# Will this change to a Trainium2 kernel pass its check?

The kernel runs 3 model parts in a row (vith, stable3, phimoe) on the 8 cores of one Trainium2 chip. It is written with Tile and Bass and kept as a source tree under src/, which a build step joins into one file. The check builds it, runs it in the instruction-level simulator with the race detector on, and compares the outputs with a reference. The source before the change passes.

## The change

~~~diff
--- a/src/phimoe/finish.py
+++ b/src/phimoe/finish.py
@@ -1,8 +1,7 @@
 from src.common.exchange import GAIN, push, to_first
 from src.common.types import OP
 from src.phimoe.config import ROWS
-def send_input(k, after_a):
-    k.pool.wait_ge(k.s.a_free, after_a)
+def send_input(k):
     for h in range(2):
         dst, src = k.t.res[:, :, h * 128 : h * 128 + 128], k.t.y1[ROWS, h * 1024 : h * 1024 + 1024]
         push(k, dst, src, k.s.r_res, k.s.t_y, rearrange="R (i p) (S n) -> S (R p) i n", sizes={"i": 2, "S": 8})
--- a/src/phimoe/norm.py
+++ b/src/phimoe/norm.py
@@ -4,11 +4,11 @@
 def give_credit(k, after_a):
     k.pool.wait_ge(k.s.a_full, after_a)
     credit(k, k.s.cr3)
+def part(k, n, quarters):
+    return norm.part(k, n, k.t.y1[ROWS, :2048], ROWS, 2048, quarters)
 def root(k, n, after_a):
-    for c in range(4):
-        k.dve.wait_ge(k.s.a_free, after_a[c // 2])
-        last = norm.part(k, n, k.t.y1[ROWS, :2048], ROWS, 2048, [c])
-    norm.root(k, n, ROWS, last)
+    k.dve.wait_ge(k.s.a_free, after_a)
+    norm.root(k, n, ROWS, part(k, n, range(2, 4)))
 def send(k, n):
     for sem in (k.s.t_p1, k.s.t_p2):
         k.dve.wait_ge(sem, 2 * SENT)
--- a/src/stable3/finish.py
+++ b/src/stable3/finish.py
@@ -1,21 +1,23 @@
 from src.common.exchange import GAIN, credit, to_first
 from src.common.fold import chunk, sums
 from src.stable3.out_proj import arrived
-def fold_rows(k, h, a):
-    s, T, pe, act, rows, slot = k.s, k.t, k.pe, k.act, slice(32, 64), k.pa[a % 2]
+def fold_rows(k, h, n):
+    s, T, pe, rows = k.s, k.t, k.pe, slice(32, 64)
+    eng, copy, free, full, ring = ((k.dve, k.dve.tensor_copy, s.d_free, s.d_full, k.pd), (k.act, k.act.copy, s.a_free, s.a_full, k.pa))[h]
+    slot = ring[n % 2]
     for i in range(2):
         pe.wait_ge(arrived(k, i)[h], GAIN)
-    pe.wait_ge(s.a_free, max(a - 1, 0))
+    pe.wait_ge(free, max(n - 1, 0))
     sums(k, slot, T.inbox3, 1280 * h, 320, last=False)
     for c in range(4):
         op = pe.matmul(slot[chunk(c), 0, :320], T.eye[:96, rows], T.y0[:, 320 * c : 320 * c + 320], start=False, stop=True)
-    op.then_inc(s.a_full, 1)
-    act.wait_ge(s.a_full, a + 1)
+    op.then_inc(full, 1)
+    eng.wait_ge(full, n + 1)
     for c in range(4):
         lo = 1280 * h + 320 * c
-        op = act.copy(T.y1[rows, lo : lo + 320], slot[chunk(c), 0, :320])
-    op.then_inc(s.a_free, 1)
-    return a + 1
+        op = copy(T.y1[rows, lo : lo + 320], slot[chunk(c), 0, :320])
+    op.then_inc(free, 1)
+    return n + 1
 def fold_tile(k, i, a):
     s, T, pe, act, slot = k.s, k.t, k.pe, k.act, k.pa[a % 2]
     pe.wait_ge(s.a_free, max(a - 1, 0))
@@ -29,11 +31,11 @@
     act.wait_ge(s.a_full, a + 1)
     act.copy(T.y1b[:, i], slot[:, :, :320]).then_inc(s.a_free, 1)
     return a + 1
-def give_credit(k, after_a):
+def give_credit(k, after_a, after_d):
     k.pool.wait_ge(k.s.a_free, after_a)
+    k.pool.wait_ge(k.s.d_free, after_d)
     credit(k, k.s.cr2)
-def send_rows(k, y1, after_a):
-    k.pool.wait_ge(k.s.a_free, after_a)
+def send_rows(k, y1):
     dst = y1[:, :].rearrange("(i r p) n -> r i p n", i=2, r=8)
     for rank, send in to_first(k):
         send(dst[rank], k.t.y1[32:64, :], k.s.r_y10, k.s.t_y)
--- a/src/stable3/order.py
+++ b/src/stable3/order.py
@@ -74,37 +74,45 @@
 def first(k, a, d, y0):
     def second_rows(a, d):
         d = vith_order.fold(k, 1, d)
-        vith_finish.norm_group(k, 8, 1, d)
+        vith_finish.norm_stats(k, 8, 1, d)
+        return a, d
+    def second_center(a, d):
+        vith_finish.norm_center(k, 8, 1)
         return a, d
     def second_columns(a, d):
         return a, vith_finish.flip_group(k, 8, 1, d)
     def third_rows(a, d):
         return a, vith_order.fold(k, 2, d)
     phimoe_load.middle_b(k)
-    a, d = pair(k, 0, a, d, v=second_rows, values=second_columns, last=third_rows)
+    a, d = pair(k, 0, a, d, v=second_rows, scores=second_center, values=second_columns, last=third_rows)
     phimoe_load.late_b(k, d)
     phimoe_load.late_a0(k)
     vith_finish.send_rows(k, y0, (2, 0), d)
     return a, d
 def second(k, a, d, y1):
     rows = []
-    def fold(a, d):
-        a = finish.fold_rows(k, len(rows), a)
+    def fold_low(a, d):
+        d = finish.fold_rows(k, 0, d)
+        k.dve.wait_ge(k.s.d_free, d)
+        phimoe_norm.part(k, 9, range(2))
+        return a, d
+    def fold_high(a, d):
+        a = finish.fold_rows(k, 1, a)
         rows.append(a)
-        if len(rows) == 2:
-            finish.give_credit(k, a)
-            phimoe_finish.send_input(k, a)
+        finish.give_credit(k, a, d)
+        phimoe_finish.send_input(k)
         return a, d
     def rows_out(a, d):
-        finish.send_rows(k, y1, rows[1])
+        finish.send_rows(k, y1)
         return a, d
     def backs(a, d):
         return a, route.backs(k, d)
     def norm(a, d):
-        phimoe_norm.root(k, 9, rows)
+        phimoe_norm.root(k, 9, rows[0])
+        phimoe_norm.send(k, 9)
         return a, d
     def send(a, d):
         phimoe_norm.send(k, 9)
         return a, d
-    return pair(k, 2, a, d, qk=fold, scores=fold, v_u=rows_out, weights=norm, values=send, last=backs)
+    return pair(k, 2, a, d, v=fold_low, qk=fold_high, v_u=rows_out, weights=norm, last=backs)
 
--- a/src/vith/finish.py
+++ b/src/vith/finish.py
@@ -22,13 +22,15 @@
         for u in us:
             dst = y0[u][:, :].rearrange("(i r p) n -> r i p n", r=8, p=16)
             send(dst[rank], k.t.y0[32 * u : 32 * u + 32, :], (k.s.r_y00, k.s.r_y01, k.s.r_y02)[u], k.s.t_y)
-def norm_group(k, n, g, after_d):
+def norm_stats(k, n, g, after_d):
     u = GROUPS[g]
     rows = slice(32 * u, 32 * u + 32)
     k.dve.wait_ge(k.s.d_free, after_d)
-    x, out = k.t.y0[rows, :], k.t.n1[rows, :]
-    norm.root(k, n, rows, norm.whole(k, n, x, rows), 3)
-    norm.center(k, n, x, rows, out)
+    norm.root(k, n, rows, norm.whole(k, n, k.t.y0[rows, :], rows), 3)
+def norm_center(k, n, g):
+    u = GROUPS[g]
+    rows = slice(32 * u, 32 * u + 32)
+    norm.center(k, n, k.t.y0[rows, :], rows, k.t.n1[rows, :])
 def flip_group(k, n, g, d):
     s, T, u = k.s, k.t, GROUPS[g]
     rows = slice(32 * u, 32 * u + 32)
--- a/src/vith/order.py
+++ b/src/vith/order.py
@@ -177,7 +177,8 @@
     for i in range(2):
         a, d = mlp.down(k, 1, i, a, d, held, None if i else lambda d: fold(k, 0, d))
         if i == 0:
-            finish.norm_group(k, 7, 0, d)
+            finish.norm_stats(k, 7, 0, d)
+            finish.norm_center(k, 7, 0)
         sends.append((i, a, d))
     for f in range(HID):
         a = mlp.up(k, 2, GROUPS[2], f, a)
~~~

## Review

The change splits the stable3 row fold between the DVE and ACT engines and moves the norm pieces between slots of pair. What does src/stable3/order.py show of pair and its callback slots?

~~~text
$ cat -n src/stable3/order.py | sed -n '1,80p'
1	from src.common import warm
2	from src.common.exchange import SENT
3	from src.common.types import FN
4	from src.phimoe import finish as phimoe_finish
5	from src.phimoe import load as phimoe_load
6	from src.phimoe import norm as phimoe_norm
7	from src.phimoe import route
8	from src.stable3 import attend, finish, out_proj, qkv
9	from src.vith import finish as vith_finish
10	from src.vith import order as vith_order
11	def chunk(k, i, c, a, d, held, ring):
12	    n = out_proj.project(k, i, c, (a, d)[ring], held, ring)
13	    a, d = (a, n) if ring else (n, d)
14	    if c % 2:
15	        out_proj.send(k, i, c // 2, a, d)
16	    return a, d
17	def scores(k, i, a, d, cols):
18	    for b in range(2):
19	        d = attend.row_max(k, i, b, d, cols)
20	    return d
21	def weights(k, i, a, lifted):
22	    for b in range(2):
23	        a = attend.weights(k, i, b, a, lifted)
24	    return a
25	def pair(k, t, a, d, **extra):
26	    u = t + 1
27	    def also(place, a, d):
28	        return extra[place](a, d) if place in extra else (a, d)
29	    a = rows = qkv.project(k, "qk", t, a)
30	    qkv.rotate(k, t, rows)
31	    d = qkv.project(k, "v", t, d, by=k.dve)
32	    d = also("v", a, d)[1]
33	    qkv.project(k, "qk", u, a + 1, range(5))
34	    cols = qkv.columns(k, t, a)
35	    if t == 0:
36	        warm.table(k, FN.Exp)
37	    a = rows = qkv.project(k, "qk", u, a + 1, range(5, 10))
38	    a, d = also("qk", a, d)
39	    d = scored = scores(k, t, a, d, cols)
40	    a, d = also("scores", a, d)
41	    qkv.project(k, "v", u, a, range(6))
42	    qkv.rotate(k, u, rows)
43	    d = lifted = attend.lift_tile(k, t, d, scored)
44	    a = qkv.project(k, "v", u, a, range(6, 10))
45	    if t == 2:
46	        phimoe_norm.give_credit(k, a)
47	        k.w3_read = a
48	    a, d = also("v_u", a, d)
49	    a = weighed = weights(k, t, a, lifted)
50	    a = cols = qkv.columns(k, u, a)
51	    a, d = also("weights", a, d)
52	    d = mixed = attend.values(k, t, d, weighed)
53	    a, d = also("values", a, d)
54	    d = attend.row_max(k, u, 0, d, cols)
55	    a = flipped = out_proj.flip_mix(k, t, a, mixed)
56	    d = scored = attend.row_max(k, u, 1, d, cols)
57	    a, d = also("mix", a, d)
58	    a, d = chunk(k, t, 0, a, d, flipped, 0)
59	    d = lifted = attend.lift_tile(k, u, d, scored)
60	    if t == 0:
61	        k.act.wait_ge(k.s.t_p0, 2 * SENT)
62	    a, d = chunk(k, t, 1, a, d, flipped, 1)
63	    a = weighed = weights(k, u, a, lifted)
64	    a, d = chunk(k, t, 2, a, d, flipped, 1)
65	    d = mixed = attend.values(k, u, d, weighed)
66	    a, d = chunk(k, t, 3, a, d, flipped, 0)
67	    a = flipped = out_proj.flip_mix(k, u, a, mixed)
68	    a, d = also("last", a, d)
69	    for c in range(4):
70	        a, d = chunk(k, u, c, a, d, flipped, c % 2)
71	        if t == 0 and c == 0:
72	            qkv.order_tokens(k, 1)
73	    return a, d
74	def first(k, a, d, y0):
75	    def second_rows(a, d):
76	        d = vith_order.fold(k, 1, d)
77	        vith_finish.norm_group(k, 8, 1, d)
78	        return a, d
79	    def second_columns(a, d):
80	        return a, vith_finish.flip_group(k, 8, 1, d)
~~~

Lines 25 to 73 show the slots: v runs after the DVE projection at line 31, qk at line 38, scores at line 40, v_u at line 48, weights at line 51. The moved norm pieces all end in a shared norm module that src/phimoe/norm.py calls. Which tiles, waits and increments does the whole of src/phimoe/norm.py use around part, root and send?

~~~text
$ cat -n src/phimoe/norm.py | sed -n '1,60p'
1	from src.common import norm
2	from src.common.exchange import GAIN, SENT, credit, push
3	from src.phimoe.config import ROWS
4	def give_credit(k, after_a):
5	    k.pool.wait_ge(k.s.a_full, after_a)
6	    credit(k, k.s.cr3)
7	def root(k, n, after_a):
8	    for c in range(4):
9	        k.dve.wait_ge(k.s.a_free, after_a[c // 2])
10	        last = norm.part(k, n, k.t.y1[ROWS, :2048], ROWS, 2048, [c])
11	    norm.root(k, n, ROWS, last)
12	def send(k, n):
13	    for sem in (k.s.t_p1, k.s.t_p2):
14	        k.dve.wait_ge(sem, 2 * SENT)
15	    norm.center(k, n, k.t.y1[ROWS, :2048], ROWS, k.t.h[ROWS, :])
16	    k.pool.wait_ge(k.s.n_xn, n + 1)
17	    k.pool.wait_ge(k.s.cr3, GAIN)
18	    push(k, k.t.hall[:], k.t.h[ROWS, :], k.s.r_h, k.s.t_h, repeat="R (i p) n -> S (R p) i n", sizes={"i": 2})
~~~

The norm is now split: statistics for columns 0 to 1023 at v, the rest plus root and send at weights. Which tiles do part, whole, root and center in src/common/norm.py read and write, and are they shared between n?

~~~text
$ cat -n src/common/norm.py | sed -n '1,60p'
1	from src.common.types import EPS, OP
2	def part(k, n, x, rows, width, quarters):
3	    w = width // 4
4	    for i in quarters:
5	        op = k.dve.bn_stats(k.t.st[rows, n % 3, i, :], x[:, i * w : (i + 1) * w])
6	    return op
7	def whole(k, n, x, rows):
8	    for i, cols in enumerate((slice(0, 512), slice(512, 1024), slice(1024, 1280))):
9	        op = k.dve.bn_stats(k.t.st[rows, n % 3, i, :], x[:, cols])
10	    return op
11	def root(k, n, rows, last, pieces=4):
12	    s, dve = k.s, k.dve
13	    st, mv = k.t.st[rows, n % 3, :pieces], k.t.mv[rows, n % 3]
14	    last.then_inc(s.n_st, 1)
15	    dve.wait_ge(s.n_st, n + 1)
16	    dve.bn_aggr(mv[:, 0:2], st[:]).then_inc(s.n_ag, 1)
17	    k.pool.wait_ge(s.n_ag, n + 1)
18	    mv = k.t.mv[:, n % 3]
19	    k.pool.tensor_tensor(mv[:, 3:4], mv[:, 1:2], k.t.eps[:, 0:1], OP.add).then_inc(s.n_sd, 1)
20	    k.pool.wait_ge(s.n_sd, n + 1)
21	    k.pool.tensor_tensor(mv[:, 2:3], mv[:, 3:4], k.t.eps[:, 1:2], OP.pow).then_inc(s.n_rs, 1)
22	def center(k, n, x, rows, out):
23	    mv = k.t.mv[rows, n % 3]
24	    k.dve.wait_ge(k.s.n_rs, n + 1)
25	    k.dve.tensor_scalar(out, x, mv[:, 0:1], mv[:, 2:3], OP.subtract, OP.mult).then_inc(k.s.n_xn, 1)
~~~

The new fold_rows picks pd or pa rings and inbox waits by h; which ring slots, semaphores and tiles do the unchanged lines of src/stable3/finish.py touch, and what does send_rows read?

~~~text
$ cat -n src/stable3/finish.py | sed -n '1,60p'
1	from src.common.exchange import GAIN, credit, to_first
2	from src.common.fold import chunk, sums
3	from src.stable3.out_proj import arrived
4	def fold_rows(k, h, a):
5	    s, T, pe, act, rows, slot = k.s, k.t, k.pe, k.act, slice(32, 64), k.pa[a % 2]
6	    for i in range(2):
7	        pe.wait_ge(arrived(k, i)[h], GAIN)
8	    pe.wait_ge(s.a_free, max(a - 1, 0))
9	    sums(k, slot, T.inbox3, 1280 * h, 320, last=False)
10	    for c in range(4):
11	        op = pe.matmul(slot[chunk(c), 0, :320], T.eye[:96, rows], T.y0[:, 320 * c : 320 * c + 320], start=False, stop=True)
12	    op.then_inc(s.a_full, 1)
13	    act.wait_ge(s.a_full, a + 1)
14	    for c in range(4):
15	        lo = 1280 * h + 320 * c
16	        op = act.copy(T.y1[rows, lo : lo + 320], slot[chunk(c), 0, :320])
17	    op.then_inc(s.a_free, 1)
18	    return a + 1
19	def fold_tile(k, i, a):
20	    s, T, pe, act, slot = k.s, k.t, k.pe, k.act, k.pa[a % 2]
21	    pe.wait_ge(s.a_free, max(a - 1, 0))
22	    for h in range(2):
23	        pe.wait_ge(arrived(k, i)[h], 2 * GAIN)
24	        for c in range(4):
25	            out, lo = slot[chunk(c), h, :320], 320 * c
26	            pe.matmul(out, T.sel[:, i, :], T.inbox3[:, i, 1280 * h + lo : 1280 * h + lo + 320], start=True, stop=False)
27	            op = pe.matmul(out, T.eye[:96, 64:96], T.y0[:, lo : lo + 320], start=False, stop=True)
28	    op.then_inc(s.a_full, 1)
29	    act.wait_ge(s.a_full, a + 1)
30	    act.copy(T.y1b[:, i], slot[:, :, :320]).then_inc(s.a_free, 1)
31	    return a + 1
32	def give_credit(k, after_a):
33	    k.pool.wait_ge(k.s.a_free, after_a)
34	    credit(k, k.s.cr2)
35	def send_rows(k, y1, after_a):
36	    k.pool.wait_ge(k.s.a_free, after_a)
37	    dst = y1[:, :].rearrange("(i r p) n -> r i p n", i=2, r=8)
38	    for rank, send in to_first(k):
39	        send(dst[rank], k.t.y1[32:64, :], k.s.r_y10, k.s.t_y)
40	def send_tile(k, i, y1, after_a):
41	    k.pool.wait_ge(k.s.a_free, after_a)
42	    dst = y1[i][:, :].rearrange("(r p) (h c n) -> r c p h n", r=8, h=2, c=4)
43	    for rank, send in to_first(k):
44	        for c in range(4):
45	            lo = 32 * c + 16 * i
46	            send(dst[rank, c], k.t.y1b[lo : lo + 16, i], (k.s.r_y11, k.s.r_y12)[i], k.s.t_y, quarter=c)
~~~

The new fold_rows also waits arrived(k, i)[h]; which semaphores does arrived return, which t_ semaphores do the sends raise, and how does project use the two rings in src/stable3/out_proj.py?

~~~text
$ cat -n src/stable3/out_proj.py | sed -n '1,60p'
1	from src.common.exchange import GAIN, SENT, scatter_tile
2	from src.common.flip import blocks
3	from src.common.stream import N
4	def flip_mix(k, i, a, after_d):
5	    s, T, pe = k.s, k.t, k.pe
6	    out = blocks(k.pa[a % 2], 3, 128)
7	    pe.wait_ge(s.d_free, after_d)
8	    pe.wait_ge(s.a_free, max(a - 1, 0))
9	    for j in range(3):
10	        op = pe.transpose(out[:, j, :], T.mix3[:, i, j * 128 : j * 128 + 128], T.eye[:])
11	    op.then_inc(s.a_full, 1)
12	    k.act.wait_ge(s.a_full, a + 1)
13	    k.act.copy(T.mT3[:, i % 2], out).then_inc(s.a_free, 1)
14	    return a + 1
15	def project(k, i, c, n, after_a, ring):
16	    s, T, pe = k.s, k.t, k.pe
17	    eng, free, full, ps = ((k.act, s.a_free, s.a_full, k.pa), (k.dve, s.d_free, s.d_full, k.pd))[ring]
18	    ps, sent = ps[n % 2], (s.t_q0, s.t_q1)[i % 2]
19	    if c == 0:
20	        pe.wait_ge(s.a_free, after_a)
21	        pe.wait_ge(s.cst, 5)
22	        for w in ("w_o30", "w_o31", "w_o32"):
23	            pe.wait_ge(s.ld[N[w] % 16], 16 * (N[w] // 16 + 1))
24	    pe.wait_ge(free, max(n - 1, 0))
25	    for u in range(2):
26	        lo = c * 640 + u * 320
27	        for j in range(3):
28	            op = pe.matmul(ps[:, u, :320], T.mT3[:, i % 2, j, :], T.w_o3[:, j, lo : lo + 320], start=j == 0, stop=j == 2)
29	    op.then_inc(full, 1)
30	    eng.wait_ge(full, n + 1)
31	    if i >= 2:
32	        eng.wait_ge(sent, 2 * SENT)
33	    out = T.part3[:, i % 2, c * 640 : c * 640 + 640].rearrange("p (u n) -> p u n", u=2)
34	    (eng.copy if eng is k.act else eng.tensor_copy)(out, ps[:, :, :320]).then_inc(free, 1)
35	    return n + 1
36	def arrived(k, i):
37	    s = k.s
38	    return ((s.r_in2, s.r_in3), (s.r_in2b, s.r_in3b))[i % 2]
39	def send(k, i, h, after_a, after_d):
40	    s, T = k.s, k.t
41	    cols = slice(h * 1280, h * 1280 + 1280)
42	    if i == 2 and h == 0:
43	        k.pool.wait_ge(s.cr2, GAIN)
44	    k.pool.wait_ge(s.a_free, after_a)
45	    k.pool.wait_ge(s.d_free, after_d)
46	    scatter_tile(k, T.inbox3[:, i % 2, cols], T.part3[:, i % 2, cols], arrived(k, i)[h], (s.t_q0, s.t_q1)[i % 2])
~~~

The v slot and the slots near it run among the QKV projections; which ring, counts, waits and engines do project, rotate and columns use in src/stable3/qkv.py?

~~~text
$ cat -n src/stable3/qkv.py | sed -n '1,75p'
1	from src.common.exchange import GAIN
2	from src.common.flip import blocks
3	from src.common.stream import N
4	from src.common.types import I32, ONE, OP
5	from src.stable3.config import HEADS, KT
6	def order_tokens(k, g):
7	    s, T = k.s, k.t
8	    k.pool.wait_ge((s.r_n1, s.r_n2)[g], GAIN)
9	    for t in range(2 * g, 2 * g + 2):
10	        src = T.alln[:, g, :, :, t % 2 * 16 : t % 2 * 16 + 16].rearrange("p r j q -> p j r q")
11	        k.pool.tensor_copy(T.hn[:, :, t * 128 : t * 128 + 128].rearrange("p j (r q) -> p j r q", r=8), src).then_inc(s.hn, 1)
12	def prepare(k, after_a):
13	    T, pool = k.t, k.pool
14	    pool.memset(T.mix3[:, :, 320:], 0.0)
15	    for n in ("cos", "sin"):
16	        pool.wait_ge(k.s.ld[N[n] % 16], 16 * (N[n] // 16 + 1))
17	    for h in range(2):
18	        half = slice(h * 10, h * 10 + 10)
19	        pool.tensor_copy(T.cs[:, :, half], T.angles[:, 0])
20	        pool.tensor_scalar(T.sn[:, :, half], T.angles[:, 1], 2.0 * h - 1.0, None, OP.mult)
21	    pool.wait_ge(k.s.a_full, after_a)
22	    pool.memset(T.v3[:, :, :, 80:81], 1.0)
23	    pool.memset(T.qk3[:, :, :HEADS, 80:82].bitcast(I32), 0)
24	    pool.memset(T.qk3[:, :, HEADS:, 80:82].bitcast(I32), ONE)
25	    pool.memset(T.qk3[:, :, :, 82:].bitcast(I32), 0).then_inc(k.s.cst_d, 1)
26	def project(k, part, t, n, js=range(KT), by=None):
27	    s, T, pe, act = k.s, k.t, k.pe, by or k.act
28	    free, full, ring = (s.d_free, s.d_full, k.pd) if by else (s.a_free, s.a_full, k.pa)
29	    slot, parts = ring[n % 2], {"qk": (0, 1), "v": (2,)}[part]
30	    if js[0] == 0:
31	        pe.wait_ge(s.hn, t + 1)
32	        pe.wait_ge(s.cb_d, 10)
33	        pe.wait_ge(free, max(n - 1, 0))
34	    for j in js:
35	        tokens = T.hn[:, j, t * 128 : t * 128 + 128]
36	        for u, x in enumerate(parts):
37	            pe.matmul(slot[:, u, :320], tokens, T.w3[:, j, x], start=j == 0, stop=False)
38	    if js[-1] < KT - 1:
39	        return n
40	    for u, x in enumerate(parts):
41	        op = pe.matmul(slot[:, u, :320], T.rows4[:], T.row3[:, :, x * 160 : x * 160 + 160], start=False, stop=True)
42	    op.then_inc(full, 1)
43	    act.wait_ge(s.cst_d, 3)
44	    act.wait_ge(full, n + 1)
45	    heads = slot[:, : len(parts), :320].rearrange("p s (h e) -> p s h e", e=80)
46	    if part == "v":
47	        (act.tensor_copy if by else act.copy)(T.v3[:, t, :, :80], heads[:, 0]).then_inc(free, 1)
48	    else:
49	        act.wait_ge(s.rp, 2 * max(t - 1, 0))
50	        rot, rest = (x.rearrange("p (s h) e -> p s h e", s=2) for x in (T.rot[:, t % 2], T.qk3[:, t]))
51	        act.copy(rot, heads[:, :, :, :20])
52	        act.copy(rest[:, :, :, 20:80], heads[:, :, :, 20:]).then_inc(s.a_free, 1)
53	    return n + 1
54	def rotate(k, t, after_a):
55	    s, T, dve = k.s, k.t, k.dve
56	    cs, sn = (x[:, t, :].unsqueeze(1).to_broadcast([128, 8, 20]) for x in (T.cs, T.sn))
57	    rot, turn = T.rot[:, t % 2], T.turn
58	    dve.wait_ge(s.cst_d, 3)
59	    dve.wait_ge(s.a_free, after_a)
60	    dve.wait_ge(s.rp, 2 * t)
61	    dve.tensor_tensor(turn[:, 0], rot, cs, OP.mult)
62	    dve.tensor_tensor(turn[:, 1, :, :10], rot[:, :, 10:], sn[:, :, :10], OP.mult)
63	    dve.tensor_tensor(turn[:, 1, :, 10:], rot[:, :, :10], sn[:, :, 10:], OP.mult).then_inc(s.rp, 1)
64	    dve.wait_ge(s.rp, 2 * t + 1)
65	    dve.tensor_tensor(T.qk3[:, t, :, :20], turn[:, 0], turn[:, 1], OP.add).then_inc(s.rp, 1)
66	def columns(k, t, a):
67	    s, T = k.s, k.t
68	    out = blocks(k.pa[a % 2], 8, 128)
69	    k.pe.wait_ge(s.rp, 2 * t + 2)
70	    k.pe.wait_ge(s.a_free, max(a - 1, 0))
71	    for i in range(8):
72	        op = k.pe.transpose(out[:, i, :], T.qk3[:, t, i, :], T.eye[:])
73	    op.then_inc(s.a_full, 1)
74	    k.act.wait_ge(s.a_full, a + 1)
75	    k.act.copy(T.qkT3[:, :, t * 128 : t * 128 + 128], out).then_inc(s.a_free, 1)
~~~

Lines 26 to 75 of qkv.py show both rings paced by counts; the new y1 writer is DVE for columns 0 to 1279, and center now writes h at weights. Where do the tiles y1, h, res, hall, st, n1, inbox3 lie?

~~~text
$ grep -rnE '\b(y1|res|hall|h|st|mv|n1|inbox3|y1b|y0|part3)\b *=|"(y1|res|hall|h|st|mv|n1|inbox3|y1b|y0|part3|eps)"' src
src/stable3/plan.py:21:    "part3": (152576, (128, 2, 2560), BF, 6, 7),
src/stable3/plan.py:22:    "y1": (178816, (64, 2560), BF, 7, 9),
src/stable3/plan.py:23:    "y1b": (20480, (128, 2, 2, 320), BF, 8, 9),
src/stable3/plan.py:25:    "inbox3": (165376, (128, 2, 2560), BF, 5, 9),
src/stable3/finish.py:42:    dst = y1[i][:, :].rearrange("(r p) (h c n) -> r c p h n", r=8, h=2, c=4)
src/stable3/out_proj.py:42:    if i == 2 and h == 0:
src/stable3/attend.py:15:        h = 2 * b + x
src/stable3/attend.py:27:        h = 2 * b + x
src/stable3/load.py:7:        load(k, f"{n}_s", t.cols[:, lo : lo + 20].rearrange("p (h j) -> p h j", h=2), I[f"stable3_{n}_a"].rearrange("(h p j) -> p h j", h=2, p=128))
src/schedule.py:23:    y0 = [nc.dram_tensor(f"y0_{u}", [256, 1280], BF) for u in range(3)]
src/schedule.py:24:    y1 = [nc.dram_tensor(f"y1_{g}", [n, 2560], BF) for g, n in enumerate((256, 128, 128))]
src/common/norm.py:13:    st, mv = k.t.st[rows, n % 3, :pieces], k.t.mv[rows, n % 3]
src/common/norm.py:18:    mv = k.t.mv[:, n % 3]
src/common/norm.py:23:    mv = k.t.mv[rows, n % 3]
src/common/consts.py:13:    "eps": (1888, (128, 2), F32, 0, 8),
src/common/consts.py:14:    "st": (1920, (128, 3, 4, 6), F32, 0, 8),
src/common/consts.py:15:    "mv": (2208, (128, 3, 8), F32, 0, 8),
src/vith/mlp.py:43:                if c == h == 0:
src/vith/mlp.py:50:        out = room[:, c * 640 : c * 640 + 640].rearrange("p (h n) -> p h n", h=2)
src/vith/plan.py:37:    "y0": (183936, (96, 1280), BF, 4, 8),
src/vith/plan.py:38:    "n1": (186496, (96, 1280), BF, 4, 5),
src/phimoe/plan.py:25:    "h": (58624, (64, 2048), BF, 7, 7),
src/phimoe/plan.py:26:    "hall": (31744, (128, 2, 2048), BF, 8, 8),
src/phimoe/plan.py:34:    "res": (177152, (128, 2, 256), BF, 7, 9),
~~~

fold_rows hands its ring slot to sums and indexes it with chunk(c), both from src/common/fold.py; the question is which PSUM partitions and banks they write, and whether a pd slot suits them as a pa slot does.

~~~text
$ cat -n src/common/fold.py | sed -n '1,50p'
1	from src.common.types import OP
2	def chunk(c):
3	    return slice(32 * c, 32 * c + 32)
4	def sums(k, slot, inbox, lo, width, last=True, sel=None):
5	    sel = sel or k.t.sel
6	    for i in range(2):
7	        for c in range(4):
8	            cols = slice(lo + c * width, lo + c * width + width)
9	            op = k.pe.matmul(slot[chunk(c), 0, :width], sel[:, i, :], inbox[:, i, cols], start=i == 0, stop=i == 1 and last)
10	    return op
11	def fold(k, d, inbox, lo, width, recv, arrivals, add, out, sel):
12	    s, pe, dve, slot = k.s, k.pe, k.dve, k.pd[d % 2]
13	    pe.wait_ge(recv, arrivals)
14	    pe.wait_ge(s.d_free, max(d - 1, 0))
15	    sums(k, slot, inbox, lo, width, sel=sel).then_inc(s.d_full, 1)
16	    dve.wait_ge(s.d_full, d + 1)
17	    for c in range(4):
18	        op = dve.tensor_tensor(out(c), slot[chunk(c), 0, :width], add(c), OP.add)
19	    op.then_inc(s.d_free, 1)
20	    return d + 1
~~~

y1 spans bytes 178816 to 183935 in phases 7 to 9, h starts at 58624 in phase 7, res at 177152 and hall at 31744. Which vith tiles overlap those spans in src/vith/plan.py?

~~~text
$ cat -n src/vith/plan.py | sed -n '1,60p'
1	from src.common.types import BF, F32
2	TENSORS = {
3	    "b_qkv": (2848, (1, 3, 160), BF, 0, 0),
4	    "row_qkv": (3808, (128, 3, 160), BF, 0, 0),
5	    "bcol_a": (4768, (128, 10, 32), BF, 0, 0),
6	    "hT": (16384, (128, 10, 768), BF, 0, 0),
7	    "xn": (31744, (128, 2, 1280), BF, 0, 0),
8	    "xn2": (71840, (128, 1280), BF, 0, 0),
9	    "w_raw": (44544, (128, 3, 10, 160), BF, 0, 0),
10	    "w_qkv": (54144, (128, 3, 10, 160), BF, 0, 0),
11	    "xs": (190336, (128, 6, 1280), BF, 0, 0),
12	    "qk": (36864, (128, 6, 4, 128), BF, 0, 1),
13	    "v": (63744, (128, 6, 2, 81), BF, 0, 1),
14	    "qkT": (65696, (128, 4, 768), BF, 0, 1),
15	    "P": (16384, (128, 2, 6, 768), BF, 1, 1),
16	    "w_o": (75776, (128, 10, 1280), BF, 0, 2),
17	    "w_up": (139776, (128, 10, 640), BF, 0, 4),
18	    "w_down": (152576, (128, 5, 1280), BF, 0, 4),
19	    "own": (165376, (96, 1280), BF, 0, 2),
20	    "b_o": (205696, (96, 1280), BF, 0, 2),
21	    "b_down": (208256, (96, 1280), BF, 0, 3),
22	    "xo": (190336, (96, 1280), F32, 1, 2),
23	    "got": (167936, (96, 8, 160), BF, 1, 2),
24	    "mix": (170496, (128, 6, 160), BF, 1, 2),
25	    "mT": (172416, (128, 10, 96), BF, 2, 2),
26	    "h2": (174336, (96, 1280), BF, 2, 2),
27	    "h2T": (176896, (128, 3, 10, 2, 16), BF, 2, 4),
28	    "x1": (178816, (96, 1280), F32, 2, 6),
29	    "all2": (16384, (128, 3, 8, 10, 2, 16), BF, 2, 4),
30	    "h2r": (183936, (128, 2, 1280), BF, 2, 3),
31	    "hid0": (50944, (128, 5, 256), BF, 3, 4),
32	    "hid1": (53504, (128, 5, 256), BF, 3, 4),
33	    "part0": (56064, (128, 1280), BF, 3, 4),
34	    "part1": (58624, (128, 1280), BF, 3, 6),
35	    "part2": (61184, (128, 1280), BF, 3, 6),
36	    "inbox": (64256, (128, 2, 2, 1280), BF, 3, 6),
37	    "y0": (183936, (96, 1280), BF, 4, 8),
38	    "n1": (186496, (96, 1280), BF, 4, 5),
39	    "nT": (189056, (128, 2, 10, 32), BF, 3, 6),
40	}
41	FIRST = ["x0a", "x0b", "x1", "w_q", "w_k", "b_q", "b_k", "x2", "x3", "x4", "x5", "w_v", "b_v", "g_a", "b_a"]
42	SECOND = [f"own{t}" for t in range(6)] + ["g_m", "b_m", "b_up", "b_o", "b_down"]
43	W_O = ["w_o0", "w_o1"]
44	THIRD = ["w_up", "w_down"]
~~~

The layout shows y1 lying on x1 (178816 to 183935) and h on part1 and part2. Open hazards: x1 reads before y1 writes, ring parity, count owners, stale callers. Both pushes and credits pass through src/common/exchange.py, and the Pool waits of send_input and send_rows are now gone. Which engine issues push, to_first, credit and scatter_tile, and what do GAIN and SENT count?

~~~text
$ cat -n src/common/exchange.py | sed -n '1,75p'
1	from concourse.replica_groups import get_cc_xor_peer_info
2	from src.common.types import ALL
3	GAIN = 16
4	SENT = 16
5	TO_FIRST = 96
6	def hello(k):
7	    k.pool.remote_sem_update_broadcast(k.s.hello, k.s.t_cr, bir_kernel_barrier=ALL)
8	def push(k, dst, src, recv, sent, **pattern):
9	    k.pool.remote_dma_broadcast_einops(dst, src, recv, sent, **pattern)
10	def scatter_tile(k, inbox, part, recv, sent):
11	    push(k, inbox, part, recv, sent, rearrange="R (S p) n -> S (R p) n")
12	def credit(k, sem):
13	    k.pool.remote_sem_update_broadcast(sem, k.s.t_cr)
14	def to_first(k):
15	    for arm in k.pool.switch_core_id():
16	        rank = arm.logical % 8
17	        peer = get_cc_xor_peer_info(arm.logical, rank, node_id_4=arm.node_id_4)
18	        def send(dst, src, recv, sent, own=True, quarter=None):
19	            mask = peer.peer_dma_mask
20	            engines = mask.bit_count() if rank or own else 0
21	            if quarter is not None:
22	                bits = [e for e in range(16) if mask >> e & 1][quarter * engines // 4 : (quarter + 1) * engines // 4]
23	                mask = sum(1 << e for e in bits)
24	            if engines:
25	                k.pool.remote_dma(dst, src, recv, sent, peer.peer_pid, peer.peer_routing_id, mask)
26	            if quarter in (None, 3):
27	                if engines < SENT:
28	                    k.pool.sem_inc(sent, SENT - engines)
29	                if rank or not own:
30	                    k.pool.sem_inc(recv, TO_FIRST if rank else SENT)
31	        yield rank, send
~~~

The new writer of y1 on the DVE must follow the last reads and writes of x1, which shares its bytes. Which lines in src/vith touch x1, y0 and xo?

~~~text
$ grep -rnE '\b(x1|y0|xo|h2T)\b' src/vith
src/vith/norm2.py:11:    return norm.part(k, n, k.t.x1[:], ROWS, 1280, range(cols.start // 320, cols.stop // 320))
src/vith/norm2.py:14:    norm.center(k, n, k.t.x1[:], ROWS, k.t.h2[:])
src/vith/norm2.py:19:    pool.tensor_tensor(T.x1[:], T.x1[:], T.b_down[:], OP.add).then_inc(s.xo, 1)
src/vith/norm2.py:28:    out, halves = T.h2T[:].rearrange("p u j i q -> p j u (i q)"), [x.rearrange("p j (u n) -> p j u n", u=3) for x in halves]
src/vith/norm2.py:45:        push(k, T.all2[:, u], T.h2T[:, u], recv, s.t_h2, repeat="R p j i q -> S p R j i q")
src/vith/order.py:154:def mlp_groups(k, a, d, y0):
src/vith/order.py:188:            finish.send_rows(k, y0, (1,), d)
src/vith/plan.py:22:    "xo": (190336, (96, 1280), F32, 1, 2),
src/vith/plan.py:27:    "h2T": (176896, (128, 3, 10, 2, 16), BF, 2, 4),
src/vith/plan.py:28:    "x1": (178816, (96, 1280), F32, 2, 6),
src/vith/plan.py:37:    "y0": (183936, (96, 1280), BF, 4, 8),
src/vith/plan.py:41:FIRST = ["x0a", "x0b", "x1", "w_q", "w_k", "b_q", "b_k", "x2", "x3", "x4", "x5", "w_v", "b_v", "g_a", "b_a"]
src/vith/finish.py:11:    k.dve.wait_ge(s.xo, 2)
src/vith/finish.py:12:    add, out = (lambda c, x=x: x[rows, 320 * c : 320 * c + 320] for x in (T.x1, T.y0))
src/vith/finish.py:19:def send_rows(k, y0, us, after_d):
src/vith/finish.py:23:            dst = y0[u][:, :].rearrange("(i r p) n -> r i p n", r=8, p=16)
src/vith/finish.py:24:            send(dst[rank], k.t.y0[32 * u : 32 * u + 32, :], (k.s.r_y00, k.s.r_y01, k.s.r_y02)[u], k.s.t_y)
src/vith/finish.py:29:    x, out = k.t.y0[rows, :], k.t.n1[rows, :]
src/vith/out_proj.py:13:    pool.tensor_tensor(T.xo[:], T.own[:], T.b_o[:], OP.add).then_inc(s.xo, 1)
src/vith/out_proj.py:44:    k.dve.wait_ge(s.xo, 1)
src/vith/out_proj.py:46:    x1, xo = (x[:, cols].rearrange("p (u n) -> p u n", u=n) for x in (T.x1, T.xo))
src/vith/out_proj.py:47:    k.dve.tensor_tensor(x1, ps[ROWS, :n, :320], xo, OP.add).then_inc(s.d_free, 1)
~~~

x1 readers are norm2, DVE fold and Pool bias. Still open: whether d_free comes from the DVE alone, stale callers, and the rows behind ROWS. Which lines show these?

~~~text
$ grep -rnE 'ROWS =|d_free, 1|inc\(free|send_input\(|norm_group\(|[^a-z]n_st|finish\.(give_credit|send_rows|fold_rows)|xo, 2' src
src/stable3/order.py:77:        vith_finish.norm_group(k, 8, 1, d)
src/stable3/order.py:87:    vith_finish.send_rows(k, y0, (2, 0), d)
src/stable3/order.py:92:        a = finish.fold_rows(k, len(rows), a)
src/stable3/order.py:95:            finish.give_credit(k, a)
src/stable3/order.py:96:            phimoe_finish.send_input(k, a)
src/stable3/order.py:99:        finish.send_rows(k, y1, rows[1])
src/stable3/out_proj.py:34:    (eng.copy if eng is k.act else eng.tensor_copy)(out, ps[:, :, :320]).then_inc(free, 1)
src/stable3/qkv.py:47:        (act.tensor_copy if by else act.copy)(T.v3[:, t, :, :80], heads[:, 0]).then_inc(free, 1)
src/common/norm.py:14:    last.then_inc(s.n_st, 1)
src/common/norm.py:15:    dve.wait_ge(s.n_st, n + 1)
src/common/fold.py:19:    op.then_inc(s.d_free, 1)
src/common/sems.py:7:    "n_st", "n_ag", "n_sd", "n_rs", "n_xn",
src/common/softmax.py:11:    k.dve.tensor_reduce(out, scores, axis, OP.max, negate=True).then_inc(s.d_free, 1)
src/common/softmax.py:20:    k.dve.tensor_copy(out, moved).then_inc(s.d_free, 1)
src/common/softmax.py:37:    dve.tensor_tensor(out, sums[:, :, :80], r.unsqueeze(2).to_broadcast([128, count, 80]), OP.mult).then_inc(s.d_free, 1)
src/vith/norm2.py:7:ROWS = slice(0, 96)
src/vith/norm2.py:32:    k.dve.tensor_copy(out[:, 4:], halves[1]).then_inc(s.d_free, 1)
src/vith/norm2.py:63:        move(out[:, lo : lo + banks * width].rearrange("p (b x) n -> p b x n", b=banks), moved).then_inc(free, 1)
src/vith/mlp.py:51:        (eng.copy if eng is k.act else eng.tensor_copy)(out, ps[:, :, :320]).then_inc(free, 1)
src/vith/order.py:152:    finish.give_credit(k, g, d)
src/vith/order.py:180:            finish.norm_group(k, 7, 0, d)
src/vith/order.py:188:            finish.send_rows(k, y0, (1,), d)
src/vith/finish.py:11:    k.dve.wait_ge(s.xo, 2)
src/vith/finish.py:25:def norm_group(k, n, g, after_d):
src/vith/finish.py:40:    k.dve.tensor_copy(T.nT[:, g], out).then_inc(s.d_free, 1)
src/vith/out_proj.py:5:ROWS = slice(0, 96)
src/vith/out_proj.py:30:    k.dve.tensor_copy(T.mT[:, 5:], halves[1]).then_inc(s.d_free, 1)
src/vith/out_proj.py:47:    k.dve.tensor_tensor(x1, ps[ROWS, :n, :320], xo, OP.add).then_inc(s.d_free, 1)
src/vith/embed.py:5:ROWS = slice(0, 128)
src/vith/prep.py:55:    dve.tensor_tensor(b_up, sums, b_up, OP.add).then_inc(s.d_free, 1)
src/phimoe/experts.py:71:        gathered(k, eng, slot, q).then_inc(free, 1)
src/phimoe/experts.py:93:    dve.tensor_tensor(T.hid_rows[:, :UNITS], T.sg[:], k.pd[d % 2][:, 0, :UNITS], OP.mult).then_inc(s.d_free, 1)
src/phimoe/experts.py:100:    flipped_units(k, k.dve.tensor_copy, k.pd[d % 2]).then_inc(s.d_free, 1)
src/phimoe/experts.py:115:        op.then_inc(free, 1)
src/phimoe/config.py:5:ROWS = slice(32, 64)
src/phimoe/route.py:37:    dve.tensor_copy(T.route[:, 8:], ps[:, 8:72]).then_inc(s.d_free, 1)
src/phimoe/route.py:63:    dve.tensor_copy(T.places[:], out).then_inc(s.d_free, 1)
src/phimoe/route.py:79:        dve.tensor_scalar(found, slot[:], T.slot[:, :1], None, OP.is_equal).then_inc(s.d_free, 1)
src/phimoe/finish.py:4:def send_input(k, after_a):
src/phimoe/finish.py:25:    dve.tensor_tensor(T.y2[:, h, i], out, T.res[:, i, h * 128 : h * 128 + 128], OP.add).then_inc(s.d_free, 1)
~~~

The last lines show the ROWS of src/phimoe/config.py as 32 to 64 and one n_st raise in common/norm.py line 14. No lines read make a hazard fire; experts.py was not read in full. Does the changed kernel pass the check?

## Verdict

1. The change puts half 0 of fold_rows on pd and the DVE at v, half 1 on pa and ACT at qk; norm 9 is split, its send moves to weights; center of norm 8 moves to scores.
2. Ring: PE waits d_free n-1 before slot n%2, as common/fold.py 14 does; half 0's fold precedes the partial project at order.py 33 and half 1's follows its end at line 37, so no open pa slot is crossed.
3. y1 shares bytes 178816 to 183935 with x1. The DVE fold reads x1 in pair 0; PE's d_free wait, then d_full, precede the new DVE write.
4. y1 reads: the DVE waits d_free d, then a_free rows[0]. Pool waits both counts in give_credit, ahead of send_input and send_rows on that queue, so their dropped waits are covered. That also covers inbox3 before cr2.
5. h overlaps part1 and part2; send keeps the t_p1 and t_p2 waits. The push to hall waits cr3, and cr3 follows the line 44 projection. res overlaps h2T; the arrival waits remain.
6. st slot 0 and mv: norm 9 is the only norm in second; n_st rises once, in root. Norm 8 keeps slot 2. n1 is flipped at values, after center.
7. Deadlock: the arrival, ring, norm and credit waits read have their increments earlier in program order, on peers too.
8. Parity shifts by one; the rings read are indexed by passed counts. Likely open: experts.py, partly seen. The heaviest risk, y1 coverage, is closed.

Forecast: passes.

## The check

~~~text
tile_stack_vith_stable3_phimoe.py: 45 modules, 1942 lines
Relative error of output 0 in the simulator: 3.501e-03
Relative error of output 1 in the simulator: 5.018e-03
Relative error of output 2 in the simulator: 6.049e-03
1 passed
~~~

## What the pass rests on

The check passed on the three outputs, so the forecast held, though a pass alone does not show which wait matters. The wait on d_free in give_credit is the candidate. Which lines of src/stable3/finish.py now hold fold_rows and give_credit, and does the wait line occur once?

~~~text
$ cat -n src/stable3/finish.py | sed -n '1,45p'
1	from src.common.exchange import GAIN, credit, to_first
2	from src.common.fold import chunk, sums
3	from src.stable3.out_proj import arrived
4	def fold_rows(k, h, n):
5	    s, T, pe, rows = k.s, k.t, k.pe, slice(32, 64)
6	    eng, copy, free, full, ring = ((k.dve, k.dve.tensor_copy, s.d_free, s.d_full, k.pd), (k.act, k.act.copy, s.a_free, s.a_full, k.pa))[h]
7	    slot = ring[n % 2]
8	    for i in range(2):
9	        pe.wait_ge(arrived(k, i)[h], GAIN)
10	    pe.wait_ge(free, max(n - 1, 0))
11	    sums(k, slot, T.inbox3, 1280 * h, 320, last=False)
12	    for c in range(4):
13	        op = pe.matmul(slot[chunk(c), 0, :320], T.eye[:96, rows], T.y0[:, 320 * c : 320 * c + 320], start=False, stop=True)
14	    op.then_inc(full, 1)
15	    eng.wait_ge(full, n + 1)
16	    for c in range(4):
17	        lo = 1280 * h + 320 * c
18	        op = copy(T.y1[rows, lo : lo + 320], slot[chunk(c), 0, :320])
19	    op.then_inc(free, 1)
20	    return n + 1
21	def fold_tile(k, i, a):
22	    s, T, pe, act, slot = k.s, k.t, k.pe, k.act, k.pa[a % 2]
23	    pe.wait_ge(s.a_free, max(a - 1, 0))
24	    for h in range(2):
25	        pe.wait_ge(arrived(k, i)[h], 2 * GAIN)
26	        for c in range(4):
27	            out, lo = slot[chunk(c), h, :320], 320 * c
28	            pe.matmul(out, T.sel[:, i, :], T.inbox3[:, i, 1280 * h + lo : 1280 * h + lo + 320], start=True, stop=False)
29	            op = pe.matmul(out, T.eye[:96, 64:96], T.y0[:, lo : lo + 320], start=False, stop=True)
30	    op.then_inc(s.a_full, 1)
31	    act.wait_ge(s.a_full, a + 1)
32	    act.copy(T.y1b[:, i], slot[:, :, :320]).then_inc(s.a_free, 1)
33	    return a + 1
34	def give_credit(k, after_a, after_d):
35	    k.pool.wait_ge(k.s.a_free, after_a)
36	    k.pool.wait_ge(k.s.d_free, after_d)
37	    credit(k, k.s.cr2)
38	def send_rows(k, y1):
39	    dst = y1[:, :].rearrange("(i r p) n -> r i p n", i=2, r=8)
40	    for rank, send in to_first(k):
41	        send(dst[rank], k.t.y1[32:64, :], k.s.r_y10, k.s.t_y)
42	def send_tile(k, i, y1, after_a):
43	    k.pool.wait_ge(k.s.a_free, after_a)
44	    dst = y1[i][:, :].rearrange("(r p) (h c n) -> r c p h n", r=8, h=2, c=4)
45	    for rank, send in to_first(k):
~~~

The candidate wait stands before send_input on the Pool, so other paths from the DVE copy to the Pool matter. Which calls now lie between fold_low, fold_high, give_credit and send_input in the changed second of src/stable3/order.py?

~~~text
$ cat -n src/stable3/order.py | sed -n '88,120p'
88	    phimoe_load.late_b(k, d)
89	    phimoe_load.late_a0(k)
90	    vith_finish.send_rows(k, y0, (2, 0), d)
91	    return a, d
92	def second(k, a, d, y1):
93	    rows = []
94	    def fold_low(a, d):
95	        d = finish.fold_rows(k, 0, d)
96	        k.dve.wait_ge(k.s.d_free, d)
97	        phimoe_norm.part(k, 9, range(2))
98	        return a, d
99	    def fold_high(a, d):
100	        a = finish.fold_rows(k, 1, a)
101	        rows.append(a)
102	        finish.give_credit(k, a, d)
103	        phimoe_finish.send_input(k)
104	        return a, d
105	    def rows_out(a, d):
106	        finish.send_rows(k, y1)
107	        return a, d
108	    def backs(a, d):
109	        return a, route.backs(k, d)
110	    def norm(a, d):
111	        phimoe_norm.root(k, 9, rows[0])
112	        phimoe_norm.send(k, 9)
113	        return a, d
114	    def send(a, d):
115	        phimoe_norm.send(k, 9)
116	        return a, d
117	    return pair(k, 2, a, d, v=fold_low, qk=fold_high, v_u=rows_out, weights=norm, last=backs)
~~~

The lines show fold_low on the DVE and fold_high on ACT, with the Pool's two waits at finish.py 35 and 36 and no wait in send_input. Line 36 occurs once. Does the check report a race when that wait alone is taken away?

The wait on d_free at line 36 of src/stable3/finish.py orders the DVE copies into y1 columns 0 to 1279 before the Pool pushes y1 to res. In the lines read, a_free at line 35 follows the ACT copies of half 1, not the DVE copies of half 0; the PE waits from fold_low to fold_high are on hn, cb_d, rp, a_free and arrivals, none of which is seen to carry a DVE step after the copy. Without line 36 the push of columns 0 to 1023 is unordered with the DVE write, so the race detector should report a data race.

~~~diff
--- a/src/stable3/finish.py
+++ b/src/stable3/finish.py
@@ -33,7 +33,6 @@
     return a + 1
 def give_credit(k, after_a, after_d):
     k.pool.wait_ge(k.s.a_free, after_a)
-    k.pool.wait_ge(k.s.d_free, after_d)
     credit(k, k.s.cr2)
 def send_rows(k, y1):
     dst = y1[:, :].rearrange("(i r p) n -> r i p n", i=2, r=8)
~~~

Data race: the race detector should raise RaceCondition between the DVE tensor_copy at finish.py line 18 into y1 and the Pool's remote push of y1 from src/phimoe/finish.py; no deadlock and likely no wrong value.

~~~text
tile_stack_vith_stable3_phimoe.py: 45 modules, 1941 lines
E   concourse.bass_interp.WorkerRaceCondition: Worker process crashed during simulation: 1 (exit code 1), 2 (exit code 1), 3 (exit code 1), 4 (exit code 1), 5 (exit code 1), 6 (exit code 1), 7 (exit code 1), 8 (exit code 1)
E   Worker 1 raised bass_rust.RaceCondition: Single-core race (core 0)
E   READ(timed_kernel/y1_166) without proper synchronization with prior op WRITE(timed_kernel/y1_166) which is DVE instruction #207, but this READ is only synchronized with DVE instructions through #205.
E   Prior Instruction I-7422 : DVE TensorCopy wait:S[d_full]>=56 out=[dt.bfloat16@timed_kernel/y1_166_set+81920:[[2560, 32], [1, 320]]] in=[dt.float32@pd1_set:[[1024, 32], [1, 320]]]  layer=timed_kernel
E   Current Instruction I-7493 :  PL RemoteDMABroadcastHostgenTriggerAnt out=[dt.bfloat16@timed_kernel/res_202_set:[[512, 128], [256, 2], [1, 128]]] in=[dt.bfloat16@timed_kernel/y1_166_set+81920:[[2560, 32], [1, 1024]]] contiguous_bytes=256 remote_sem=142 remote_sem_name=r_res local_sem_update=SyncUpdate(sync_type='semaphore', id=156, ant_name='t_y', update_mode='sem-add-imm', update_value=16, update_reg=None) src_stride_d=256 src_stride_i=4194304 src_stride_j=262144 dst_stride_s=4194304 dst_stride_i=512 dst_stride_j=262144 dim_i=2 dim_j=16 dst_shared=False cce=0 cce_dtype=0 replica_group_size=8 port_peer_only=False  layer=timed_kernel
E   Prior WRITE AP: PhysicalAccessPattern(ap=[[2560, 32], [1, 320]], offset=81920, dtype=dt.bfloat16, dynamic_ap_info=None, memref='timed_kernel/y1_166', memsetref='timed_kernel/y1_166_set', shape_register=None, bass_ap=None)
E   Current READ AP: PhysicalAccessPattern(ap=[[2560, 16], [40960, 2], [1, 128]], offset=81920, dtype=dt.bfloat16, dynamic_ap_info=None, memref='timed_kernel/y1_166', memsetref='timed_kernel/y1_166_set', shape_register=None, bass_ap=None)
E   Shadow view of prior WRITE:1690
E   Shadow view of current READ:1747
E   Prior Instruction Traceback:
E     File "test_sim_stack_vith_stable3_phimoe.py", line 1161, in test_tile_stack_vith_stable3_phimoe
E       _rtest()
E     File "test_sim_stack_vith_stable3_phimoe.py", line 867, in test_tile_stack_vith_stable3_phimoe
E       _ret = tile_stack_vith_stable3_phimoe_kernel(tc, ins, outs)
E     File "src/main.py:13, in tile_stack_vith_stable3_phimoe_kernel
E       schedule__run(common_kernel__open_kernel(tc, ins, outs))
E     File "src/schedule.py:42, in schedule__run
E       a, d = stable3_order__second(k, a, d, y1[0])
E     File "src/stable3/order.py:117, in stable3_order__second
E       return stable3_order__pair(k, 2, a, d, v=fold_low, qk=fold_high, v_u=rows_out, weights=norm, last=backs)
E     File "src/stable3/order.py:32, in stable3_order__pair
E       d = also("v", a, d)[1]
E     File "src/stable3/order.py:28, in also
E       return extra[place](a, d) if place in extra else (a, d)
E     File "src/stable3/order.py:95, in fold_low
E       d = stable3_finish__fold_rows(k, 0, d)
E     File "src/stable3/finish.py:18, in stable3_finish__fold_rows
E       op = copy(T.y1[rows, lo : lo + 320], slot[common_fold__chunk(c), 0, :320])
E   Current Instruction Traceback:
E     File "test_sim_stack_vith_stable3_phimoe.py", line 1161, in test_tile_stack_vith_stable3_phimoe
E       _rtest()
E     File "test_sim_stack_vith_stable3_phimoe.py", line 867, in test_tile_stack_vith_stable3_phimoe
E       _ret = tile_stack_vith_stable3_phimoe_kernel(tc, ins, outs)
E     File "src/main.py:13, in tile_stack_vith_stable3_phimoe_kernel
E       schedule__run(common_kernel__open_kernel(tc, ins, outs))
E     File "src/schedule.py:42, in schedule__run
E       a, d = stable3_order__second(k, a, d, y1[0])
E     File "src/stable3/order.py:117, in stable3_order__second
E       return stable3_order__pair(k, 2, a, d, v=fold_low, qk=fold_high, v_u=rows_out, weights=norm, last=backs)
E     File "src/stable3/order.py:38, in stable3_order__pair
...
E     File "concourse/bass.py", line 830, in remote_dma_broadcast_einops
E   caused by RuntimeError: in instruction I-7493: OpDebugInfo(OpDebugInfoData { op_name: None, tensorizer_id: None, filename: Some("tile_stack_vith_stable3_phimoe.py"), lineno: Some(270), bass_funcname: Some("common_exchange__push"), kernel_name: Some("test_tile_stack_vith_stable3_phimoe:timed_kernel"), 
E   (The other workers' errors are in this exception's `raised`, and on stderr.)
1 failed
~~~

## Why

In the passing version, fold_rows in src/stable3/finish.py fills y1 columns 0 to 1279 on the DVE and columns 1280 to 2559 on ACT. give_credit makes the Pool wait on a_free and d_free before send_input, in src/phimoe/finish.py, pushes y1 columns 0 to 2047 to res. With the d_free wait alone removed, the check raised RaceCondition: the push read y1 columns that DVE instruction #207 wrote, while the push was synchronized with the DVE only through #205. That run isolates this wait; the runs do not isolate the a_free wait, the split of norm 9 or the later center of norm 8. In these runs and the source before the change, the push to res passed where the Pool had first waited on the count of each engine that copied into the pushed columns, and raced where one was missing.

Read before the verdict: src/stable3/order.py:1-80, src/phimoe/norm.py:1-60, src/common/norm.py:1-60, src/stable3/finish.py:1-60, src/stable3/out_proj.py:1-60, src/stable3/qkv.py:1-75, src/common/fold.py:1-50, src/vith/plan.py:1-60, src/common/exchange.py:1-75.
